# Will this change to a Trainium2 kernel pass its check?

The kernel runs 3 model parts in a row (olmo, olmoed, whisper) on the 8 cores of one Trainium2 chip. It is written with Tile and Bass and kept as a source tree under src/, which a build step joins into one file. The check builds it, runs it in the instruction-level simulator with the race detector on, and compares the outputs with a reference. The source before the change passes.

## The change

~~~diff
--- a/src/common/arena.py
+++ b/src/common/arena.py
@@ -35,18 +35,20 @@
     def __init__(self, arena, index, banks, stream, credits):
         self.arena, self.tc, self.nc, self.consts = arena, arena.tc, arena.nc, arena.consts
         self.index, self.banks, self.axis = index, dict(zip("UV", banks)), AXIS_X
-        self.stream, self.credits, self.line = stream, credits, arena.line
+        self.stream, self.credits = stream, credits
     def sb(self, name, shape, dtype=BF16):
         return self.arena.sb(f"{name}.{self.index}", shape, dtype)
     def bank(self, which, shape, dtype=F32):
         return self.arena.bank(self.banks[which], shape, dtype)
-    def close(self, i=0):
-        part = self.line.exchange.parts[i]
-        self.line.exchange.close(i)
-        for name, tile in part.items():
-            if name in self.credits:
-                probe = self.arena.sb("probe", [1, 1], F32)
-                self.stream.allow(self.credits[name], self.nc.gpsimd.tensor_copy(probe[:], first(tile)))
+    @property
+    def phase(self):
+        return self.arena.line.phase
+    def close(self, name):
+        tile = self.phase[name]
+        self.phase.close(name)
+        if name in self.credits:
+            probe = self.arena.sb("probe", [1, 1], F32)
+            self.stream.allow(self.credits[name], self.nc.gpsimd.tensor_copy(probe[:], first(tile)))
 def first(tile):
     ap = tile[:1]
     while len(ap.shape) > 2:
--- a/src/common/exchange.py
+++ b/src/common/exchange.py
@@ -2,31 +2,28 @@
 ROWS = "R p f -> S p R f"
 ON_ROWS = "R p f -> S (R p) f"
 SPREAD = "R t S c -> S t R c"
-class Exchange:
+class Phase:
     def __init__(self, tc, parts):
-        self.parts, self.incs, self.left = parts, [0] * len(parts), len(parts)
-        outs = [t[:] for part in parts for t in part.values()]
+        self.parts, self.incs, self.left = parts, dict.fromkeys(parts, 0), set(parts)
+        outs = [t[:] for tiles in parts.values() for t in tiles]
         self.context = tc.collective(replica_groups=GROUPS, shared_outs=outs, sems=len(parts))
         self.handle = self.context.__enter__()
+        self.sems = dict(zip(parts, self.handle.sems))
     def __getitem__(self, name):
-        return next(part[name] for part in self.parts if name in part)
-    def _send(self, name, out, mine, **pattern):
-        i = next(i for i, part in enumerate(self.parts) if name in part)
-        self.incs[i] += self.handle.remote_dma_broadcast_einops(out, mine, remote_sem=self.handle.sems[i], **pattern)
-    def gather(self, name, mine, pattern):
-        self._send(name, self[name][:], mine, repeat=pattern)
+        return self.parts[name][0]
+    def gather(self, name, mine, pattern, i=0):
+        self.incs[name] += self.handle.remote_dma_broadcast_einops(self.parts[name][i][:], mine, remote_sem=self.sems[name], repeat=pattern)
     def spread(self, name, mine, pattern, rows):
-        self._send(name, self[name][:rows], mine, rearrange=pattern)
-    def close(self, i=0):
-        self.handle.wait_inc(self.handle.sems[i], self.incs[i], acquire=[t[:] for t in self.parts[i].values()])
-        self.left -= 1
+        self.incs[name] += self.handle.remote_dma_broadcast_einops(self[name][:rows], mine, remote_sem=self.sems[name], rearrange=pattern)
+    def close(self, name):
+        self.handle.wait_inc(self.sems[name], self.incs[name], acquire=[t[:] for t in self.parts[name]])
+        self.left.remove(name)
         if not self.left:
             self.context.__exit__(None, None, None)
 class Line:
     def __init__(self, tc):
-        self.tc, self.exchange = tc, None
-    def expect(self, *parts):
-        assert self.exchange is None or not self.exchange.left, "the last exchange is still open"
-        self.exchange = Exchange(self.tc, parts)
-        return self.exchange
+        self.tc, self.phase = tc, None
+    def open(self, parts):
+        assert self.phase is None or not self.phase.left, f"still open: {self.phase.left}"
+        self.phase = Phase(self.tc, parts)
 
--- a/src/common/heads.py
+++ b/src/common/heads.py
@@ -15,6 +15,8 @@
     for k in range(16):
         nc.tensor.matmul(bank[:], hT[:, k, :], w[k], start=k == 0, stop=k == 15)
     w.done()
+def parts(lane, pages):
+    return [[lane.sb("ss_all", [CORES * 2 * len(pages), P], F32)]] + [[lane.arena.sb(p, [P, CORES, 2 * P])] for p in pages]
 class Heads:
     def __init__(self, lane, cfg, tables, kT, values):
         self.lane, self.cfg, self.tables, self.kT, self.values = lane, cfg, tables, kT, values
@@ -45,16 +47,15 @@
         nc.tensor.matmul(rows[:], self.ss[:], c.ident32[:], start=True, stop=True)
         mine = lane.sb("ss_rows", [2 * n, P], F32)
         nc.scalar.copy(mine[:], rows[:])
-        x = lane.line.exchange
-        x.gather("ss", mine[:], ON_ROWS)
-        lane.close()
+        x, ss = lane.phase, self.names[0]
+        x.gather(ss, mine[:], ON_ROWS)
+        lane.close(ss)
         qT = self.turn("qT", [self.rot[g][:, h, :] for g in range(n) for h in range(2)])
         self.qT = lane.sb("qT", [P, 2 * n, P])
         nc.vector.tensor_copy(self.qT[:], qT[:])
         yield 500, self.cfg.gap
         total = self.bank("row", [P, 2 * n])
-        nc.tensor.matmul(total[:], x["ss"][:], c.pick[2 * n][:], start=True, stop=True)
-        lane.line.expect(*({f"mix{g}": lane.arena.sb(p, [P, CORES, 2 * P])} for g, p in enumerate(self.mix_pages)))
+        nc.tensor.matmul(total[:], x[ss][:], c.pick[2 * n][:], start=True, stop=True)
         f, self.scales = lane.sb("factors", [P, 2 * n], F32), lane.sb("scales", [P, 2, n], F32)
         inverse_root(lane, f[:], total[:], 2048, self.cfg.eps)
         if self.r is not None:
@@ -108,10 +109,10 @@
         nc.scalar.activation(recip[:], sums[:], ACT.Ln)
         nc.scalar.activation(recip[:], recip[:], ACT.Exp, scale=-1.0)
         nc.vector.tensor_tensor(mixT[:], mix[:], recip[:], op=ALU.mult)
-        x = lane.line.exchange
-        x.gather(f"mix{g}", mixT[:].rearrange("p h t -> p (h t)"), ROWS)
-        lane.close(g)
-        return x[f"mix{g}"][:].rearrange("p r (h t) -> p (r h) t", h=2)
+        x, name = lane.phase, self.names[1 + g]
+        x.gather(name, mixT[:].rearrange("p h t -> p (h t)"), ROWS)
+        lane.close(name)
+        return x[name][:].rearrange("p r (h t) -> p (r h) t", h=2)
     def out_project(self, g, heads, wo):
         y = self.bank(f"y{g}", [P, 2, P])
         for m in range(2):
@@ -119,9 +120,8 @@
                 self.nc.tensor.matmul(y[:, m, :], wo[k][:, m * P : (m + 1) * P], heads[:, k, :], start=k == 0, stop=k == 15)
         wo.done()
         return y
-    def run(self, x, w, mix_pages, r=None, before=None):
-        self.mix_pages, n = mix_pages, 2 * self.n
-        self.lane.line.expect({"ss": self.lane.sb("ss_all", [CORES * n, P], F32)})
+    def run(self, x, w, names, r=None, before=None):
+        self.names = names
         yield from self.project(x, w, r, before)
         yield from self.norm_factors()
         yield from self.weigh()
--- a/src/common/layout.py
+++ b/src/common/layout.py
@@ -2,7 +2,7 @@
 SLOT_BYTES = 8192
 SLOTS = 16
 FIXED = [("ident", 256), ("mask", 256), ("ones", 256), ("ones32", 512), ("ident32", 512), ("scalars", 32), ("probe", 32), ("pick_2", 32), ("pick_4", 32)]
-FIXED += [("vec_1", 128), ("vec_2", 352), ("mem_kT", 4608), ("mem_v", 3840)]
+FIXED += [("vec_1", 128), ("vec_2", 352), ("mem_kT", 4608), ("mem_v", 3840), ("sums_x", 768)]
 FIXED += [(f"{k}_{i}", 1024) for i in range(3) for k in ("cos_table", "sin_table")]
 FIXED += [("kT_1", 1024), ("kT_2", 512)] + [(f"values_{i}", 512) for i in range(3)] + [("own", 1024), ("own_out", 512), ("gates", 32)]
 ROT = [("rot_0", 1024), ("rot_1", 1024), ("qT", 1024)]
@@ -28,24 +28,24 @@
 ]
 SMALL = [
     [("ss_all", 512), ("rows_0", 512), ("rows_1", 512), ("ss", 32), ("factors", 32), ("scales", 32), ("top", 32), ("r", 32), ("factor", 32)],
-    [("rows_0", 512), ("all_sums", 768), ("top", 32), ("merge_top", 96), ("merge_sum", 96), ("merge_w", 160), ("merge_s", 160), ("merge_r", 96)],
+    [("rows_0", 512), ("top", 32), ("merge_top", 96), ("merge_sum", 96), ("merge_w", 160), ("merge_s", 160), ("merge_r", 96)],
 ]
 GLU = [("clamped", 1024), ("sig", 1024), ("pre", 1024), ("hid", 512), ("hidT_0", 512), ("hidT_1", 512)]
 PAGES = [
-    ["x_nat_0", "mix_all_0", "rs_out_0", "mix_all_2", "rs_out_2", "nat_2", "rs_out_3"],
-    ["x_nat_1", "mix_all_1", "rs_out_1", "nat_0"],
-    ["y_all_0", "rs_in_0", "h_all_2"],
-    ["y_all_1", "rs_in_1", "nat_1"],
-    ["y2_all_0", "rs_in_2"],
-    ["y2_all_1", "out_all"],
+    ["x_nat_0", "mix_all_0", "rs_in_0", "rs_out_2", "nat_2", "rs_out_3"],
+    ["x_nat_1", "mix_all_1", "y2_all_0", "rs_in_2"],
+    ["y_all_0", "mix_all_2", "nat_0"],
+    ["y_all_1", "h_all_2"],
+    ["rs_in_1", "nat_1"],
+    ["y2_all_1"],
     [["xT_1"]],
     [],
-    ["hT_2", "x4T"],
+    ["rs_out_0", "hT_2", "rs_out_1", "x4T"],
 ]
 OVER_PAGES = {
-    1: [("mix_all_3", 4608), ("x_all_3", 3072), ("ln_t", 1920), ("ln_h", 1920), ("partials", 5440)],
-    6: [("bias_v", 640), ("q_self", 960), ("q_cross", 960), ("own_3", 768), ("rs_in_3", 4096)],
-    8: [("cos_raw", 384), ("sin_raw", 384), ("gain_rows", 2048), ("vec_rows_1", 256), ("vec_rows_2", 256), ("bias_cv", 640)],
+    1: [("mix_all_3", 4608), ("x_all_c", 3072), ("x_all_m", 3072), ("partials", 5440), ("sums_c", 768), ("sums_m", 768)],
+    6: [("bias_v", 640), ("q_self", 960), ("q_cross", 960), ("own_3", 768), ("ln_t", 1920), ("ln_h", 1920), ("vec_rows_2", 256)],
+    8: [("cos_raw", 384), ("sin_raw", 384), ("gain_rows", 2048), ("vec_rows_1", 256), ("bias_cv", 640)],
 }
 def build_plan():
     plan = {}
--- a/src/common/norms.py
+++ b/src/common/norms.py
@@ -14,19 +14,20 @@
     row = lane.sb(f"row_{tile}", [1, P], F32)
     nc.scalar.copy(row[:], total[:])
     return row
-def own_part(lane, page, tile=0):
-    return {f"own{tile}": lane.arena.sb(page, [P, CORES, 2 * P]), f"rows{tile}": lane.sb(f"rows_{tile}", [CORES, P], F32)}
-def send_own(lane, own, squares, tile=0):
-    x = lane.line.exchange
-    x.gather(f"own{tile}", own[:].rearrange("p m t -> p (m t)"), ROWS)
-    x.gather(f"rows{tile}", square_row(lane, squares, tile)[:], ON_ROWS)
-    lane.close(tile)
-    return x[f"own{tile}"][:].rearrange("p r (m t) -> p (r m) t", m=2), x[f"rows{tile}"]
-def send_scaled(lane, y, gain, tile=0):
+def own_part(lane, page, row):
+    return [lane.arena.sb(page, [P, CORES, 2 * P]), lane.sb(f"rows_{row}", [CORES, P], F32)]
+def send_own(lane, name, own, squares, tile=0):
+    x = lane.phase
+    x.gather(name, own[:].rearrange("p m t -> p (m t)"), ROWS)
+    x.gather(name, square_row(lane, squares, tile)[:], ON_ROWS, 1)
+    lane.close(name)
+    every, rows = x.parts[name]
+    return every[:].rearrange("p r (m t) -> p (r m) t", m=2), rows
+def send_scaled(lane, name, y, gain, tile=0):
     yg = lane.sb(f"yg_{tile}", [P, 2, P])
     for m in range(2):
         lane.nc.vector.tensor_scalar(yg[:, m, :], y[:, m, :], gain[:, m : m + 1], None, op0=ALU.mult)
-    return send_own(lane, yg, y[:], tile)
+    return send_own(lane, name, yg, y[:], tile)
 def add_normed(lane, every, rows, eps, x):
     nc = lane.nc
     total = lane.bank("V", [P, P])
--- a/src/common/reduce.py
+++ b/src/common/reduce.py
@@ -1,14 +1,15 @@
 from src.common.consts import CORES, P
 from src.common.exchange import SPREAD
-def send_partials(lane, accs, mine, page, tokens=P):
-    nc = lane.nc
-    x = lane.line.expect({"partials": lane.arena.sb(page, [P, CORES, 256])})
+def partials_part(arena, page):
+    return [arena.sb(page, [P, CORES, 256])]
+def send_partials(lane, name, accs, mine, tokens=P):
+    nc, x = lane.nc, lane.phase
     flat = mine[:].rearrange("t s c -> t (s c)")
     for n, acc in enumerate(accs):
         (nc.vector.tensor_copy if n % 2 else nc.scalar.copy)(flat[:tokens, n * 512 : n * 512 + acc.shape[1]], acc[:tokens])
-    x.spread("partials", mine[:tokens], SPREAD, tokens)
-    lane.close()
-    return x["partials"]
+    x.spread(name, mine[:tokens], SPREAD, tokens)
+    lane.close(name)
+    return x[name]
 def sum_received(lane, every, tokens=P):
     y = lane.bank("U", [P, 2, tokens])
     for m in range(2):
--- a/src/olmo/config.py
+++ b/src/olmo/config.py
@@ -10,6 +10,6 @@
 GAP_FEED = 600
 GAP_SEND, GAP_SETTLE = 8500, 8500
 CREDIT = 16
-CREDITS = {"own0": 9}
-SETTLE_CREDITS = {"partials": 2, "own0": 4}
+CREDITS = {"y_0": 9}
+SETTLE_CREDITS = {"sum_0": 2, "y2_0": 4}
 
--- a/src/olmo/stages.py
+++ b/src/olmo/stages.py
@@ -1,9 +1,9 @@
 from src.common.consts import CORES, P
 from src.common.glu import glu
-from src.common.heads import Heads
+from src.common.heads import Heads, parts
 from src.common.norms import add_normed, own_part, send_scaled
 from src.common.order import chain
-from src.common.reduce import send_partials, sum_received
+from src.common.reduce import partials_part, send_partials, sum_received
 from src.common.transpose import to_channels, to_natural
 from src.olmo import config
 def load_x(arena, w, g):
@@ -16,16 +16,19 @@
         self.x = arena.sb("xT_1", [P, 16, 2 * P])
     def tile(self, g):
         return self.x[:, :, g * P : (g + 1) * P]
+    def parts(self):
+        lane = self.lane
+        heads = parts(lane, ("mix_all_0", "mix_all_1"))
+        return dict(zip(("ss", "mix_0", "mix_1"), heads)) | {f"y_{g}": own_part(lane, f"y_all_{g}", g) for g in range(2)}
     def attend(self, nats, w, tables, values, aside):
         arena, lane, gain = self.arena, self.lane, "olmo_g_a2"
         turn = lambda g: to_channels(arena, config.TURN_BANKS, nats[g], self.tile(g))
         yield from turn(0)
         heads = Heads(lane, config.HEADS, tables, arena.sb("kT_1", [P, 2, 2 * P]), values)
-        mixes = yield from heads.run(self.x, w, ("mix_all_0", "mix_all_1"), before=lambda g: g and chain(turn(1), aside))
-        lane.line.expect(own_part(lane, "y_all_0", 0), own_part(lane, "y_all_1", 1))
+        mixes = yield from heads.run(self.x, w, ("ss", "mix_0", "mix_1"), before=lambda g: g and chain(turn(1), aside))
         sent = []
         for g in range(2):
-            sent.append(send_scaled(lane, heads.out_project(g, mixes[g], w["o"]), self.vec[gain], g))
+            sent.append(send_scaled(lane, f"y_{g}", heads.out_project(g, mixes[g], w["o"]), self.vec[gain], g))
             yield 3500, config.GAP_OUT * g
         self.second = sent[1]
         add_normed(lane, *sent[0], config.EPS, self.tile(0))
@@ -39,13 +42,14 @@
     def feed(self, blocks, gap):
         self.accs = []
         yield from glu(self.arena, self.x, [lambda b=b: b for b in blocks], self.accs, gap=gap)
+    def parts(self, lane):
+        g = self.g
+        return {f"sum_{g}": partials_part(self.arena, f"rs_in_{g}"), f"y2_{g}": own_part(lane, f"y2_all_{g}", 0)}
     def send(self, lane):
-        self.received = send_partials(lane, self.accs, self.arena.sb(f"rs_out_{self.g}", [P, CORES, 256]), f"rs_in_{self.g}")
+        self.received = send_partials(lane, f"sum_{self.g}", self.accs, self.arena.sb(f"rs_out_{self.g}", [P, CORES, 256]))
         yield 0, config.GAP_SEND
     def settle(self, lane):
-        y = sum_received(lane, self.received)
-        lane.line.expect(own_part(lane, f"y2_all_{self.g}"))
-        sent = send_scaled(lane, y, self.vec["olmo_g_m2"])
+        sent = send_scaled(lane, f"y2_{self.g}", sum_received(lane, self.received), self.vec["olmo_g_m2"])
         yield 1800, config.GAP_SETTLE
         add_normed(lane, *sent, config.EPS, self.x)
         yield 300, 1000
--- a/src/olmoed/config.py
+++ b/src/olmoed/config.py
@@ -5,7 +5,7 @@
 LANE_BANKS = (6, 7)
 EXPERTS = 4
 GAP_SEND = 4000
-CREDITS = {"ss": 3, "mix0": 2, "own0": 26, "partials": 0}
+CREDITS = {"ss_2": 3, "mix_2": 2, "h": 26, "sum_2": 0}
 GAP = 300
 WAIT = 2700
 
--- a/src/olmoed/stages.py
+++ b/src/olmoed/stages.py
@@ -1,9 +1,9 @@
 import concourse.bass as bass
 from src.common.consts import ACT, ALU, CORES, F32, P
 from src.common.glu import glu
-from src.common.heads import Heads
+from src.common.heads import Heads, parts
 from src.common.norms import inverse_root, own_part, send_own
-from src.common.reduce import send_partials, sum_received
+from src.common.reduce import partials_part, send_partials, sum_received
 from src.olmoed import config, plan
 def scaled_input(arena, x, gain):
     h = arena.sb("hT_2", [P, 16, P])
@@ -33,19 +33,23 @@
         self.arena, self.lane, self.vec = arena, lane, vec
         self.weights = plan.attention_weights(stream, w)
         self.blocks = plan.expert_blocks(stream, w, config.EXPERTS)
+    def parts(self):
+        lane = self.lane
+        return dict(zip(("ss_2", "mix_2"), parts(lane, ("mix_all_2",)))) | {"h": own_part(lane, "h_all_2", 1)}
+    def late_parts(self):
+        return {"sum_2": partials_part(self.arena, "rs_in_2")}
     def attend(self, x, table, values, pid):
         arena, lane, nc, vec = self.arena, self.lane, self.lane.nc, self.vec
         h, kT = scaled_input(arena, x, vec["olmoed_g_a"]), arena.sb("kT_2", [P, 2, P])
         heads = Heads(lane, config.HEADS, [lambda: table], kT, values)
-        (mix,) = yield from heads.run(h, self.weights, ("mix_all_2",), input_factor(lane, x))
-        lane.line.expect(own_part(lane, "h_all_2"))
+        (mix,) = yield from heads.run(h, self.weights, ("ss_2", "mix_2"), input_factor(lane, x))
         y = heads.out_project(0, mix, self.weights["o"])
         self.own = own = arena.sb("own", [P, 2, P], F32)
         nc.vector.tensor_tensor(own[:], x[:, bass.ds(pid * 2, 2), :], y[:], op=ALU.add)
         h = lane.sb("yg_0", [P, 2, P])
         for m in range(2):
             nc.vector.tensor_scalar(h[:, m, :], own[:, m, :], vec["olmoed_g_m"][:, m : m + 1], None, op0=ALU.mult)
-        self.h, self.rows = send_own(lane, h, own[:])
+        self.h, self.rows = send_own(lane, "h", h, own[:])
         yield 3500, config.GAP_SEND
     def experts(self, gates):
         arena, lane = self.arena, self.lane
@@ -56,7 +60,7 @@
         yield from glu(arena, self.h, self.blocks, self.accs, r, lambda u: factor[:, u // 2 : u // 2 + 1], gap=config.GAP)
     def send(self):
         lane = self.lane
-        self.received = send_partials(lane, self.accs, self.arena.sb("rs_out_2", [P, CORES, 256]), "rs_in_2")
+        self.received = send_partials(lane, "sum_2", self.accs, self.arena.sb("rs_out_2", [P, CORES, 256]))
         yield 0, 3500
     def settle(self):
         y = sum_received(self.lane, self.received)
--- a/src/schedule.py
+++ b/src/schedule.py
@@ -52,17 +52,27 @@
             made.append(table(2))
             yield 300, 0
         first = olmo.Layer(arena, lane(0, olmo_config.LANE_BANKS, olmo_config.CREDITS), vec)
+        line = arena.line
+        line.open(first.parts())
         side = weave(first.attend(x_nat, weights, [lambda: table(0), lambda: table(1)], values[:2], aside()), memory.fill())
         a, b = (olmo.TokenTile(first, g) for g in range(2))
+        def open_next():
+            line.open(a.parts(lanes[0]) | block.parts() | b.parts(lanes[1]))
+            yield 300, 0
         lanes = [lane(i, olmo_config.SETTLE_BANKS, c) for i, c in enumerate((olmo_config.SETTLE_CREDITS, {}))]
-        finish(weave(a.feed(blocks, olmo_config.GAP_FEED), chain(first.attend_second(), side or ())))
+        lanes = [lane(i, olmo_config.SETTLE_BANKS, c) for i, c in enumerate((olmo_config.SETTLE_CREDITS, {}))]
+        feed = a.feed(blocks, olmo_config.GAP_FEED)
+        finish(weave(feed, chain(first.attend_second(), open_next(), side or ())))
         side = weave(chain(a.send(lanes[0]), a.settle(lanes[0])), b.feed(blocks, 0))
         finish(weave(block.attend(a.x, made[0], values[2:], pid), side))
         pause = lambda: iter([(olmoed_config.WAIT, 0)])
         stores = [olmo.store(arena, t, g, outs[0], (6, 7)) for g, t in enumerate((a, b))]
         last = whisper.Block(arena, lane(1, whisper_config.BANKS, whisper_config.CREDITS), stream, w3, vec3)
         last.load()
-        side = chain(b.send(lanes[1]), pause(), b.settle(lanes[1]), *stores)
+        def open_last():
+            line.open(block.late_parts() | last.first_parts())
+            yield 300, 0
+        side = chain(b.send(lanes[1]), pause(), b.settle(lanes[1]), open_last(), *stores)
         finish(weave(block.experts(gates), side))
         whisper_plan.add_vectors(vec3, w3, whisper_plan.own_columns(nc.sync))
         vec3.load(nc.sync)
@@ -73,6 +83,7 @@
         nat = arena.sb("nat_2", [P, 2048])
         warm = warmth(arena, 5, made[0][0][:].rearrange("p h a e -> p (h a e)"))
         weave(last.enter(mine), warm)
+        line.open(last.parts())
         side = chain(to_natural(arena, (4,), last.input, nat), warm)
         weave(last.attend(), side)
         nc.scalar.dma_start(out=outs[1], in_=nat[:])
--- a/src/whisper/block.py
+++ b/src/whisper/block.py
@@ -1,11 +1,11 @@
 from src.common.consts import F32, P
 from src.whisper import config as c
 from src.whisper import plan
-from src.whisper.cross import cross_attention, expect_partials, merge
-from src.whisper.ffn import feed, finish, split_own
-from src.whisper.norm import expect_own, layer_norm, send_own
+from src.whisper.cross import cross_attention, merge, merge_part
+from src.whisper.ffn import feed, finish, parts, split_own
+from src.whisper.norm import layer_norm, own_part, send_own
 from src.whisper.project import accumulate, add_own
-from src.whisper.selfattn import expect_heads, project_heads, self_attention
+from src.whisper.selfattn import heads_part, project_heads, self_attention
 class Block:
     def __init__(self, arena, lane, stream, w, vec):
         self.arena, self.lane, self.nc, self.stream, self.w = arena, lane, arena.nc, stream, w
@@ -15,6 +15,7 @@
         at = plan.own_columns(self.nc.sync)
         self.wt = {k: s.k_tiles(w[f"w_{k}"]) for k in ("q", "k", "v")}
         self.wt["o"] = plan.self_out(s, w["w_o"], at)
+        self.slot = s.scratch([P, 16, 256])
         self.wt["cq"] = s.k_tiles(w["w_cq"])
         self.wt["co"] = plan.cross_out(s, w["w_co"], at)
         self.wt |= {k: s.k_tiles(w[f"w_{k}"]) for k in ("up", "down")}
@@ -25,46 +26,46 @@
         nc.sync.dma_start(out=self.bias_v[:], in_=self.w["b_v"].partition_broadcast(P))
         for q in (self.q_self, self.q_cross):
             nc.gpsimd.memset(q[:], 0.0)
-    def send(self, x):
-        x, self.sums = send_own(self.lane, x)
+    def first_parts(self):
+        return {"x": own_part(self.lane, "x4T", P, "sums_x")}
+    def parts(self):
+        arena, out = self.arena, {"heads": heads_part(self.arena), "merge": merge_part(self.arena)}
+        return out | {k: own_part(self.lane, f"x_all_{k}", c.T, f"sums_{k}") for k in ("c", "m")} | parts(self.slot[0])
+    def send(self, name, x):
+        x, self.sums = send_own(self.lane, name, x)
         self.x = x[:, : c.KT, : c.T]
         return x
-    def send_own(self):
+    def send_own(self, name):
         x = self.lane.sb("x", [P, 2, c.T])
         self.nc.vector.tensor_copy(x[:], self.own[:])
-        self.send(x)
+        self.send(name, x)
     def enter(self, mine):
-        expect_own(self.lane, "x4T", P)
-        self.input = self.send(mine)
+        self.input = self.send("x", mine)
         self.own = self.arena.sb("own_3", [P, 2, c.T], F32)
         self.nc.vector.tensor_copy(self.own[:], mine[:, :, : c.T])
         yield 300, 3000
     def attend(self):
         lane, nc, v = self.lane, self.nc, self.vec
-        expect_heads(lane)
         h = layer_norm(lane, self.x, self.sums, v("g_a"), v("b_a"))
         yield 300, 2400
         heads = yield from self_attention(lane, h, self.wt, {"q": v("b_q"), "k": v("b_k")}, self.bias_v, self.q_self, (0, 1, 2, 3, 7))
         y = yield from project_heads(lane, heads, self.wt["o"])
-        expect_own(lane, "x_all_3", c.T)
         for k in ("q", "k", "v"):
             self.wt[k].done()
         add_own(nc, self.own, y, v("b_o"))
-        self.send_own()
+        self.send_own("c")
         yield 1500, 3000
     def cross(self, memory):
         lane, v = self.lane, self.vec
-        expect_partials(lane)
         h = layer_norm(lane, self.x, self.sums, v("g_c"), v("b_c"))
         yield 300, 2400
         partial = yield from cross_attention(lane, h, self.wt["cq"], v("b_cq"), self.q_cross, memory)
         mixed = yield from merge(lane, partial)
-        expect_own(lane, "x_all_3", c.T)
         y = lane.bank("U", [P, 2, c.T])
         accumulate(self.nc, y, [(self.wt["co"][k], mixed[:, k, :]) for k in range(c.KT)])
         self.wt["co"].done()
         add_own(self.nc, self.own, y, v("b_co"))
-        self.send_own()
+        self.send_own("m")
         yield 2000, 3000
     def feed(self, out):
         lane, v = self.lane, self.vec
--- a/src/whisper/config.py
+++ b/src/whisper/config.py
@@ -11,5 +11,5 @@
 BANKS = (6, 7)
 MEMORY_BANKS = (6, 7)
 PARTS = ((0, 128), (128, 128), (256, 64))
-CREDITS = {"sums": 4, "heads": 1, "partials": 1}
+CREDITS = {"x": 5, "heads": 1, "c": 4, "merge": 1}
 
--- a/src/whisper/cross.py
+++ b/src/whisper/cross.py
@@ -43,14 +43,14 @@
     nc.vector.tensor_copy(partial[:, :WORDS].bitcast(BF16).rearrange("t (h e) -> t h e", h=c.HEADS), out[:])
     yield 5000, 0
     return partial
-def expect_partials(lane):
-    lane.line.expect({"partials": lane.arena.sb("partials", [c.T, CORES, WORDS + 2 * c.HEADS], F32)})
+def merge_part(arena):
+    return [arena.sb("partials", [c.T, CORES, WORDS + 2 * c.HEADS], F32)]
 def merge(lane, partial):
     nc, T, arena, H = lane.nc, c.T, lane.arena, c.HEADS
-    x = lane.line.exchange
-    every = x["partials"]
-    x.gather("partials", partial[:], ROWS)
-    lane.close()
+    x = lane.phase
+    every = x["merge"]
+    x.gather("merge", partial[:], ROWS)
+    lane.close("merge")
     yield 0, 3000
     pairs = every[:].rearrange("t (g b) w -> t g b w", b=2)
     sums, low = pairs[:, :, :, WORDS : WORDS + H], pairs[:, :, :, WORDS + H :]
--- a/src/whisper/ffn.py
+++ b/src/whisper/ffn.py
@@ -3,6 +3,8 @@
 from src.common.reduce import send_partials
 from src.whisper import config as c
 HID = 5
+def parts(slot):
+    return {"sum_3": [slot[:, :CORES, :]], "out": [slot[: c.T, CORES:, :]]}
 def hidden(lane, h, w, bias):
     nc, out = lane.nc, lane.arena.bank(4, [P, HID, c.T])
     for f in range(HID):
@@ -23,7 +25,7 @@
         for n, a in enumerate(accs):
             nc.tensor.matmul(a[:], hid[:, f, :], w["down"][f][:, n * 512 : n * 512 + a.shape[1]], start=f == 0, stop=f == HID - 1)
     w["down"].done()
-    every = send_partials(lane, accs, mine, "rs_in_3", c.T)
+    every = send_partials(lane, "sum_3", accs, mine, c.T)
     yield 5000, 3500
     return every
 def split_own(lane, own, bias):
@@ -36,7 +38,7 @@
     return high, low
 def finish(lane, every, terms, out):
     nc, T, ident = lane.nc, c.T, lane.consts.ident
-    x = lane.line.expect({"out": lane.arena.sb("out_all", [T, CORES, 256])})
+    x = lane.phase
     y = lane.bank("U", [T, 256])
     for r in range(CORES):
         nc.tensor.matmul(y[:], ident[:T, :T], every[:T, r, :], start=r == 0, stop=False)
@@ -46,6 +48,6 @@
     nat = lane.sb("nat", [T, 256])
     nc.vector.tensor_copy(nat[:], y[:])
     x.gather("out", nat[:], ROWS)
-    lane.close()
+    lane.close("out")
     nc.sync.dma_start(out=out, in_=x["out"][:, : c.OWNERS, :].rearrange("t r c -> t (r c)"))
 
--- a/src/whisper/norm.py
+++ b/src/whisper/norm.py
@@ -1,11 +1,11 @@
 from src.common.consts import ACT, ALU, CORES, F32, P
 from src.common.exchange import ON_ROWS, ROWS
 from src.whisper import config as c
-def expect_own(lane, page, tokens):
-    lane.line.expect({"x": lane.arena.sb(page, [P, CORES, 2 * tokens]), "sums": lane.sb("all_sums", [CORES, 2 * c.T], F32)})
-def send_own(lane, x):
-    nc, T, exchange = lane.nc, c.T, lane.line.exchange
-    exchange.gather("x", x[:].rearrange("p m t -> p (m t)"), ROWS)
+def own_part(lane, page, tokens, sums):
+    return [lane.arena.sb(page, [P, CORES, 2 * tokens]), lane.arena.sb(sums, [CORES, 2 * c.T], F32)]
+def send_own(lane, name, x):
+    nc, T, phase = lane.nc, c.T, lane.phase
+    phase.gather(name, x[:].rearrange("p m t -> p (m t)"), ROWS)
     sq = lane.sb("squares", [P, 2, T], F32)
     nc.scalar.activation(sq[:], x[:, :, :T], ACT.Square)
     total = lane.bank("V", [1, 2, T])
@@ -14,9 +14,10 @@
             nc.tensor.matmul(total[:, i, :], ones[:, :1], src[:, m, :T], start=m == 0, stop=m == 1)
     sums = lane.sb("sums", [1, 2 * T], F32)
     nc.scalar.copy(sums[:], total[:].rearrange("o i t -> o (i t)"))
-    exchange.gather("sums", sums[:], ON_ROWS)
-    lane.close()
-    return exchange["x"][:].rearrange("p r (m t) -> p (r m) t", m=2), exchange["sums"]
+    phase.gather(name, sums[:], ON_ROWS, 1)
+    lane.close(name)
+    every, sums = phase.parts[name]
+    return every[:].rearrange("p r (m t) -> p (r m) t", m=2), sums
 def layer_norm(lane, x, sums, gain, bias):
     nc, T, half = lane.nc, c.T, c.KT // 2
     share = lane.sb("share", [c.OWNERS, P], F32)
--- a/src/whisper/selfattn.py
+++ b/src/whisper/selfattn.py
@@ -41,16 +41,16 @@
     for rows, which, n in ((slice(0, 64), slice(0, 5, 2), 3), (slice(64, 128), slice(1, 4, 2), 2)):
         nc.vector.tensor_tensor(heads[rows, :n, :], mix[rows, which, :], inverse[rows, which, :], op=ALU.mult)
     return heads
-def expect_heads(lane):
-    lane.line.expect({"heads": lane.arena.sb("mix_all_3", [P, CORES, 3 * c.T])})
+def heads_part(arena):
+    return [arena.sb("mix_all_3", [P, CORES, 3 * c.T])]
 def lane0(arena, name, shape, dtype=None):
     return arena.sb(f"{name}.0", shape, dtype) if dtype else arena.sb(f"{name}.0", shape)
 def project_heads(lane, heads, wo):
     T = c.T
-    x = lane.line.exchange
+    x = lane.phase
     every = x["heads"]
     x.gather("heads", heads[:].rearrange("p i t -> p (i t)"), ROWS)
-    lane.close()
+    lane.close("heads")
     yield 500, 3000
     steps = [(wo[0][:n, i, g], every[:n, 2 * g, i * T : (i + 1) * T]) for g in range(c.GROUPS) for i, (_, n) in enumerate(c.PARTS)]
     y = lane.bank("U", [P, 2, T])
~~~

## Review

The diff reorders PAGES and OVER_PAGES in src/common/layout.py and moves many tiles to other pages. The first question is how build_plan turns these lists into byte offsets and which tiles then share bytes.

~~~text
$ cat -n src/common/layout.py | sed -n '1,80p'
1	PAGE = 4096
2	SLOT_BYTES = 8192
3	SLOTS = 16
4	FIXED = [("ident", 256), ("mask", 256), ("ones", 256), ("ones32", 512), ("ident32", 512), ("scalars", 32), ("probe", 32), ("pick_2", 32), ("pick_4", 32)]
5	FIXED += [("vec_1", 128), ("vec_2", 352), ("mem_kT", 4608), ("mem_v", 3840)]
6	FIXED += [(f"{k}_{i}", 1024) for i in range(3) for k in ("cos_table", "sin_table")]
7	FIXED += [("kT_1", 1024), ("kT_2", 512)] + [(f"values_{i}", 512) for i in range(3)] + [("own", 1024), ("own_out", 512), ("gates", 32)]
8	ROT = [("rot_0", 1024), ("rot_1", 1024), ("qT", 1024)]
9	HEADS = [("pT_0", 512), ("pT_1", 1024), ("mixT_0", 512), ("mixT_1", 512)]
10	TILE = lambda g: [(f"{n}_{g}", 512) for n in ("yg", "sq", "row")]
11	NORM = [("log", 512), ("rbc", 256), ("part0", 1024), ("part1", 1024)]
12	LANES = [
13	    [
14	        ROT + [("rope_a", 1024), ("rope_b", 1024)],
15	        ROT + [("ss_rows", 512)],
16	        ROT + HEADS + [("probs_0", 512), ("probs_1", 1024)],
17	        ROT + HEADS + [("recip_0", 1024), ("recip_1", 1024)],
18	        TILE(0) + TILE(1) + NORM,
19	        [("sq_a", 1024), ("sq_b", 1024)],
20	        [("kT", 576), ("v", 640), ("shifted", 1920), ("weights", 960), ("weightsT", 960), ("inverse", 1920)],
21	        [("cross_0", 1536), ("cross_1", 1536), ("cross_2", 1536), ("crossT_0", 1152), ("crossT_1", 1152), ("partial", 704)],
22	    ],
23	    [
24	        TILE(0) + NORM,
25	        [("heads", 576), ("x", 384), ("squares", 768), ("sums", 768), ("share", 512), ("mean", 384), ("var", 384), ("inv", 384), ("hid_T", 960), ("high", 384), ("low", 384), ("nat", 512)],
26	        [("even", 2560), ("odd", 2560), ("mixed", 1920)],
27	    ],
28	]
29	SMALL = [
30	    [("ss_all", 512), ("rows_0", 512), ("rows_1", 512), ("ss", 32), ("factors", 32), ("scales", 32), ("top", 32), ("r", 32), ("factor", 32)],
31	    [("rows_0", 512), ("all_sums", 768), ("top", 32), ("merge_top", 96), ("merge_sum", 96), ("merge_w", 160), ("merge_s", 160), ("merge_r", 96)],
32	]
33	GLU = [("clamped", 1024), ("sig", 1024), ("pre", 1024), ("hid", 512), ("hidT_0", 512), ("hidT_1", 512)]
34	PAGES = [
35	    ["x_nat_0", "mix_all_0", "rs_out_0", "mix_all_2", "rs_out_2", "nat_2", "rs_out_3"],
36	    ["x_nat_1", "mix_all_1", "rs_out_1", "nat_0"],
37	    ["y_all_0", "rs_in_0", "h_all_2"],
38	    ["y_all_1", "rs_in_1", "nat_1"],
39	    ["y2_all_0", "rs_in_2"],
40	    ["y2_all_1", "out_all"],
41	    [["xT_1"]],
42	    [],
43	    ["hT_2", "x4T"],
44	]
45	OVER_PAGES = {
46	    1: [("mix_all_3", 4608), ("x_all_3", 3072), ("ln_t", 1920), ("ln_h", 1920), ("partials", 5440)],
47	    6: [("bias_v", 640), ("q_self", 960), ("q_cross", 960), ("own_3", 768), ("rs_in_3", 4096)],
48	    8: [("cos_raw", 384), ("sin_raw", 384), ("gain_rows", 2048), ("vec_rows_1", 256), ("vec_rows_2", 256), ("bias_cv", 640)],
49	}
50	def build_plan():
51	    plan = {}
52	    def put(entries, at, suffix=""):
53	        for name, size in entries:
54	            plan[name + suffix] = (at, size)
55	            at += -(-size // 32) * 32
56	        return at
57	    at = put(FIXED + GLU, 0)
58	    for lane, groups in enumerate(LANES):
59	        at = put(SMALL[lane], at, f".{lane}")
60	        at = max(put(group, at, f".{lane}") for group in groups)
61	    for i, names in enumerate(PAGES):
62	        end = put(OVER_PAGES.get(i, ()), at)
63	        assert end <= at + PAGE * (len(PAGES) - i)
64	        for name in names:
65	            put([(name, PAGE)] if isinstance(name, str) else [(name[0], 2 * PAGE)], at)
66	        at += PAGE
67	    return plan, at
~~~

Every page starts 4096 bytes after the previous one; rs_out_0 joins hT_2 and x4T on page 8, and vec_rows_2 moves into page 6 and 7 with xT_1. From the src/schedule.py hunks: in which order do these writers run?

~~~text
$ cat -n src/schedule.py | sed -n '1,80p'
1	from src.common.arena import Arena, Lane
2	from src.common.consts import ENGINES, P
3	from src.common.order import chain, finish, warmth, weave
4	from src.common.rope import tables
5	from src.common.stream import Stream
6	from src.common.transpose import to_natural
7	from src.common.vectors import Vectors, load_all
8	from src.olmo import config as olmo_config
9	from src.olmo import plan as olmo_plan
10	from src.olmo import stages as olmo
11	from src.olmoed import config as olmoed_config
12	from src.olmoed import stages as olmoed
13	from src.whisper import block as whisper
14	from src.whisper import config as whisper_config
15	from src.whisper import memory as whisper_memory
16	from src.whisper import plan as whisper_plan
17	ORDERED = {ENGINES.PE, ENGINES.Activation, ENGINES.DVE, ENGINES.Pool, ENGINES.SP}
18	def load_rope(arena, w1, w2):
19	    raw = [arena.sb(n, [P, 3, 64]) for n in ("cos_raw", "sin_raw")]
20	    gains = arena.sb("gain_rows", [1, 2, 512])
21	    loads = []
22	    for i, (w, part) in enumerate(((w1, slice(0, 2)), (w2, slice(2, 3)))):
23	        loads += [(t[:, part, :], w[k].rearrange("(g p) e -> p g e", p=P)) for k, t in zip(("cos", "sin"), raw)]
24	        loads += [(gains[:, i, 256 * j : 256 * (j + 1)], w[k].unsqueeze(0)) for j, k in enumerate(("g_qn", "g_kn"))]
25	    load_all(arena.tc, arena.nc.scalar, loads, [*raw, gains], "rope")
26	    return lambda i: tables(arena, i, 5, gains[:, i // 2, :], *(t[:, i, :] for t in raw))
27	def run(tc, ins, outs):
28	    nc = tc.nc
29	    layers = {n: {k.removeprefix(n + "_"): v for k, v in ins.items() if k.startswith(n + "_")} for n in ("olmo", "olmoed", "whisper")}
30	    w1, w2, w3 = layers.values()
31	    with tc.manual_schedule(engines=ORDERED):
32	        arena = Arena(tc)
33	        stream, vec, vec3 = Stream(arena), Vectors(arena, 1), Vectors(arena, 2)
34	        pid = nc.vector.partition_id()
35	        x_nat = [olmo.load_x(arena, w1, 0)]
36	        table = load_rope(arena, w1, w2)
37	        lane = lambda i, banks, credits: Lane(arena, i, banks, stream, credits)
38	        weights = olmo_plan.attention_weights(stream, w1)
39	        memory = whisper_memory.Memory(arena, stream, w3, vec)
40	        blocks = olmo_plan.glu_blocks(stream, w1)
41	        block = olmoed.Block(arena, lane(0, olmoed_config.LANE_BANKS, olmoed_config.CREDITS), stream, w2, vec)
42	        stream.allow(3)
43	        x_nat.append(olmo.load_x(arena, w1, 1))
44	        for name, src in (("olmo_g_a2", w1["g_a2"]), ("olmo_g_m2", w1["g_m2"]), ("olmoed_g_a", w2["g_a"]), ("olmoed_g_m", w2["g_m"]), ("whisper_b_ck", w3["b_ck"])):
45	            vec.add(name, src)
46	        gates = arena.sb("gates", [P, olmoed_config.EXPERTS])
47	        vec.load(nc.sync, [(gates, w2["gates"]), (memory.bias, w3["b_cv"].partition_broadcast(P))])
48	        stream.allow(olmo_config.CREDIT - 3)
49	        values, made = [arena.sb(f"values_{i}", [P, 256]) for i in range(3)], []
50	        def aside():
51	            vec.flip(5)
52	            made.append(table(2))
53	            yield 300, 0
54	        first = olmo.Layer(arena, lane(0, olmo_config.LANE_BANKS, olmo_config.CREDITS), vec)
55	        side = weave(first.attend(x_nat, weights, [lambda: table(0), lambda: table(1)], values[:2], aside()), memory.fill())
56	        a, b = (olmo.TokenTile(first, g) for g in range(2))
57	        lanes = [lane(i, olmo_config.SETTLE_BANKS, c) for i, c in enumerate((olmo_config.SETTLE_CREDITS, {}))]
58	        finish(weave(a.feed(blocks, olmo_config.GAP_FEED), chain(first.attend_second(), side or ())))
59	        side = weave(chain(a.send(lanes[0]), a.settle(lanes[0])), b.feed(blocks, 0))
60	        finish(weave(block.attend(a.x, made[0], values[2:], pid), side))
61	        pause = lambda: iter([(olmoed_config.WAIT, 0)])
62	        stores = [olmo.store(arena, t, g, outs[0], (6, 7)) for g, t in enumerate((a, b))]
63	        last = whisper.Block(arena, lane(1, whisper_config.BANKS, whisper_config.CREDITS), stream, w3, vec3)
64	        last.load()
65	        side = chain(b.send(lanes[1]), pause(), b.settle(lanes[1]), *stores)
66	        finish(weave(block.experts(gates), side))
67	        whisper_plan.add_vectors(vec3, w3, whisper_plan.own_columns(nc.sync))
68	        vec3.load(nc.sync)
69	        last.prepare()
70	        finish(block.send())
71	        vec3.flip(0)
72	        mine = block.settle()
73	        nat = arena.sb("nat_2", [P, 2048])
74	        warm = warmth(arena, 5, made[0][0][:].rearrange("p h a e -> p (h a e)"))
75	        weave(last.enter(mine), warm)
76	        side = chain(to_natural(arena, (4,), last.input, nat), warm)
77	        weave(last.attend(), side)
78	        nc.scalar.dma_start(out=outs[1], in_=nat[:])
79	        weave(chain(last.cross(memory), last.feed(outs[2])), warm)
80	        arena.close()
~~~

The earlier layout lines put vec_rows_2 at byte 7168 of page 6 after the change, being 640+960+960+768+1920+1920. Who takes vec_rows, the page 8 tiles and the stream's scratch, and where is weave defined?

~~~text
$ grep -rnE 'vec_rows|def weave|def chain|def finish|def scratch|\.scratch\(|hT_2|rs_out|"xT_1"|"nat|nat_|SLOTS|ln_t|ln_h|gain_rows|add_vectors' src
src/olmoed/stages.py:9:    h = arena.sb("hT_2", [P, 16, P])
src/olmoed/stages.py:59:        self.received = send_partials(lane, self.accs, self.arena.sb("rs_out_2", [P, CORES, 256]), "rs_in_2")
src/whisper/norm.py:32:    t, h = lane.arena.sb("ln_t", [P, c.KT, T]), lane.arena.sb("ln_h", [P, c.KT, T])
src/whisper/plan.py:12:def add_vectors(vec, w, at):
src/whisper/memory.py:13:        self.parts = [stream.scratch([P, c.KT // 2, c.FRAMES]) for _ in range(2)]
src/whisper/ffn.py:18:    mine = arena.sb("rs_out_3", [P, CORES, 256])
src/whisper/ffn.py:37:def finish(lane, every, terms, out):
src/whisper/ffn.py:46:    nat = lane.sb("nat", [T, 256])
src/schedule.py:20:    gains = arena.sb("gain_rows", [1, 2, 512])
src/schedule.py:67:        whisper_plan.add_vectors(vec3, w3, whisper_plan.own_columns(nc.sync))
src/schedule.py:73:        nat = arena.sb("nat_2", [P, 2048])
src/common/arena.py:6:from src.common.layout import SLOT_BYTES, SLOTS, build_plan
src/common/arena.py:27:        assert i < SLOTS
src/common/stream.py:3:from src.common.layout import SLOT_BYTES, SLOTS
src/common/stream.py:19:        self.next, self.owner = 0, [None] * SLOTS
src/common/stream.py:21:        self.loaded = [self.tc.alloc_semaphore(f"loaded{i}") for i in range(SLOTS)]
src/common/stream.py:23:        owner = self.owner[self.next % SLOTS]
src/common/stream.py:33:        i = self.next % SLOTS
src/common/stream.py:48:    def scratch(self, shape):
src/common/order.py:1:def weave(main, side=None):
src/common/order.py:12:def finish(side):
src/common/order.py:15:def chain(*stages):
src/common/consts.py:32:        nc.scalar.preload_act_table_set("natural_log_exp_and_others")
src/common/vectors.py:15:        self.rows = self.arena.sb(f"vec_rows_{self.group}", [P, P], BF16)
src/common/layout.py:3:SLOTS = 16
src/common/layout.py:25:        [("heads", 576), ("x", 384), ("squares", 768), ("sums", 768), ("share", 512), ("mean", 384), ("var", 384), ("inv", 384), ("hid_T", 960), ("high", 384), ("low", 384), ("nat", 512)],
src/common/layout.py:35:    ["x_nat_0", "mix_all_0", "rs_out_0", "mix_all_2", "rs_out_2", "nat_2", "rs_out_3"],
src/common/layout.py:36:    ["x_nat_1", "mix_all_1", "rs_out_1", "nat_0"],
src/common/layout.py:38:    ["y_all_1", "rs_in_1", "nat_1"],
src/common/layout.py:41:    [["xT_1"]],
src/common/layout.py:43:    ["hT_2", "x4T"],
src/common/layout.py:46:    1: [("mix_all_3", 4608), ("x_all_3", 3072), ("ln_t", 1920), ("ln_h", 1920), ("partials", 5440)],
src/common/layout.py:48:    8: [("cos_raw", 384), ("sin_raw", 384), ("gain_rows", 2048), ("vec_rows_1", 256), ("vec_rows_2", 256), ("bias_cv", 640)],
src/olmo/stages.py:10:    nat = arena.sb(f"x_nat_{g}", [P, 2048])
src/olmo/stages.py:16:        self.x = arena.sb("xT_1", [P, 16, 2 * P])
src/olmo/stages.py:43:        self.received = send_partials(lane, self.accs, self.arena.sb(f"rs_out_{self.g}", [P, CORES, 256]), f"rs_in_{self.g}")
src/olmo/stages.py:53:    nat = arena.sb(f"nat_{g}", [P, 2048])
~~~

src/schedule.py puts block.experts with both stores (line 66) before vec3.load (line 68) and last.prepare (line 69). The grep shows vec_rows allocated at src/common/vectors.py:15. Which engines and waits order the load into vec_rows_2, and which semaphore does it use?

~~~text
$ cat -n src/common/vectors.py | sed -n '1,60p'
1	from src.common.consts import BF16, F32, P
2	class Vectors:
3	    def __init__(self, arena, group):
4	        self.arena, self.group, self.at, self.next, self.pieces = arena, group, {}, 0, []
5	    def add(self, name, src):
6	        n, first = src.shape[0], self.next
7	        full = n // P
8	        if full:
9	            self.pieces.append((slice(first, first + full), P, src[: full * P].rearrange("(k p) -> k p", p=P)))
10	        if n % P:
11	            self.pieces.append((slice(first + full, first + full + 1), n % P, src[full * P :].rearrange("(k p) -> k p", k=1)))
12	        self.next += -(-n // P)
13	        self.at[name] = (first, self.next)
14	    def load(self, queue, also=()):
15	        self.rows = self.arena.sb(f"vec_rows_{self.group}", [P, P], BF16)
16	        self.arena.nc.gpsimd.memset(self.rows[:], 0.0)
17	        loads = [(self.rows[rows, :n], src) for rows, n, src in self.pieces] + [(t[:], src) for t, src in also]
18	        load_all(self.arena.tc, queue, loads, [self.rows, *(t for t, _ in also)], f"vectors_{self.group}")
19	    def flip(self, bank):
20	        nc, arena = self.arena.nc, self.arena
21	        t = arena.bank(bank, [P, P], BF16)
22	        nc.tensor.transpose(t[:], self.rows[:], arena.consts.ident[:])
23	        self.columns = arena.sb(f"vec_{self.group}", [P, self.next], F32)
24	        nc.vector.tensor_copy(self.columns[:], t[:, : self.next])
25	    def __getitem__(self, name):
26	        a, b = self.at[name]
27	        return self.columns[:, a:b]
28	def load_all(tc, queue, loads, tiles, name):
29	    sem = tc.alloc_semaphore(name)
30	    with tc.tile_critical(name=name, done={(sem, 16 * len(loads)): [t[:] for t in tiles]}):
31	        for dst, src in loads:
32	            queue.dma_start(out=dst, in_=src).then_inc(sem, 16)
~~~

The diff takes last.load()'s new stream.scratch at src/whisper/block.py between the w_o and w_cq tiles. The grep shows scratch at src/common/stream.py:48. When is such a slot freed and who waits for it before it is filled?

~~~text
$ cat -n src/common/stream.py | sed -n '1,80p'
1	from collections import deque
2	from concourse import mybir
3	from src.common.layout import SLOT_BYTES, SLOTS
4	SLOT = SLOT_BYTES // 2
5	ROW = 512
6	class Weights:
7	    def __init__(self, stream, uses):
8	        self.stream, self.views, self.uses = stream, [], uses
9	    def __getitem__(self, k):
10	        while k >= len(self.views):
11	            self.stream.queue.popleft()()
12	        return self.views[k]
13	    def done(self):
14	        self.uses -= 1
15	        self.stream.pump()
16	class Stream:
17	    def __init__(self, arena):
18	        self.arena, self.nc, self.tc = arena, arena.nc, arena.tc
19	        self.next, self.owner = 0, [None] * SLOTS
20	        self.queue, self.gate, self.credit = deque(), None, 0
21	        self.loaded = [self.tc.alloc_semaphore(f"loaded{i}") for i in range(SLOTS)]
22	    def free(self):
23	        owner = self.owner[self.next % SLOTS]
24	        return owner is None or owner.uses <= 0
25	    def pump(self):
26	        while self.queue and self.credit > 0 and self.free():
27	            self.credit -= 1
28	            self.queue.popleft()()
29	    def allow(self, count, behind=None):
30	        self.credit, self.gate = count, behind
31	        self.pump()
32	    def take(self, weights):
33	        i = self.next % SLOTS
34	        self.next += 1
35	        assert self.owner[i] is None or self.owner[i].uses <= 0, f"slot {i} is taken before its last reader"
36	        self.owner[i] = weights
37	        return i, self.arena.slot(i)
38	    def load(self, weights, pieces):
39	        i, slot = self.take(weights)
40	        with self.tc.tile_critical(name=f"load{self.next}", done={(self.loaded[i], 16 * len(pieces)): [slot[:]]}) as section:
41	            for view, src in pieces:
42	                self.nc.sync.dma_start(out=view(slot), in_=src).then_inc(self.loaded[i], 16)
43	        if self.gate is not None:
44	            info = mybir.DependencyInfo(mybir.DependencyClass.Sync, mybir.DependencyReason.DATA)
45	            self.tc.add_manual_dep(section, self.gate.ins.name, info, reason="the stream pauses for an exchange")
46	            self.gate = None
47	        return slot
48	    def scratch(self, shape):
49	        out = Weights(self, 1)
50	        view = lambda t: t[:, : shape[1] * shape[2]].rearrange("p (a b) -> p a b", a=shape[1])
51	        self.queue.append(lambda: out.views.append(view(self.take(out)[1])))
52	        return out
53	    def k_tiles(self, ws, cols=None, first=0, count=None, uses=1, width=None):
54	        ws = ws if isinstance(ws, list) else [ws]
55	        count = count or ws[0].shape[0] // 128
56	        cols = cols or slice(0, width or ws[0].shape[1])
57	        width = cols.stop - cols.start
58	        total = width * len(ws)
59	        out, per_slot = Weights(self, uses), SLOT // total
60	        def start(j, n):
61	            pieces = []
62	            for i, w in enumerate(ws):
63	                for c in range(0, width, ROW if width > 2 * ROW else width):
64	                    e = min(c + ROW, width) if width > 2 * ROW else width
65	                    src = w[first + 128 * j : first + 128 * (j + n), cols.start + c : cols.start + e].rearrange("(j p) c -> p j c", p=128)
66	                    view = lambda t, a=i * width + c, b=i * width + e: t[:, : n * total].rearrange("p (j c) -> p j c", j=n)[:, :, a:b]
67	                    pieces.append((view, src))
68	            slot = self.load(out, pieces)
69	            out.views += [slot[:, k * total : (k + 1) * total] for k in range(n)]
70	        for j in range(0, count, per_slot):
71	            self.queue.append(lambda j=j: start(j, min(per_slot, count - j)))
72	        return out
~~~

The diff now opens several tiles long before use through arena.sb in src/common/arena.py. How does sb place a tile?

~~~text
$ cat -n src/common/arena.py | sed -n '1,60p'
1	from contextlib import ExitStack
2	from math import prod
3	import concourse.bass as bass
4	from src.common.consts import AXIS_X, BF16, F32, P, Consts
5	from src.common.exchange import Line
6	from src.common.layout import SLOT_BYTES, SLOTS, build_plan
7	BANK_BYTES = 2048
8	SIZES = {BF16: 2, F32: 4}
9	class Arena:
10	    def __init__(self, tc):
11	        self.tc, self.nc = tc, tc.nc
12	        self.plan, self.ring_at = build_plan()
13	        self.stack = ExitStack()
14	        self.sbuf = self.stack.enter_context(tc.tile_pool(name="sbuf", bufs=1))
15	        self.psum = self.stack.enter_context(tc.tile_pool(name="psum", bufs=1, space=bass.MemoryType.PSUM))
16	        self.made, self.line = 0, Line(tc)
17	        self.consts = Consts(self)
18	    def _tile(self, pool, name, shape, dtype, offset):
19	        self.made += 1
20	        name = f"{name.replace('.', '_l')}_{self.made}"
21	        return pool.tile(shape, dtype, name=name, tag=name, offset=offset)
22	    def sb(self, name, shape, dtype=BF16):
23	        at, size = self.plan[name]
24	        assert prod(shape[1:]) * SIZES[dtype] <= size, (name, shape)
25	        return self._tile(self.sbuf, name, shape, dtype, at)
26	    def slot(self, i):
27	        assert i < SLOTS
28	        return self._tile(self.sbuf, f"slot{i}", [P, SLOT_BYTES // 2], BF16, self.ring_at + i * SLOT_BYTES)
29	    def bank(self, n, shape, dtype=F32, banks=1):
30	        assert prod(shape[1:]) * SIZES[dtype] <= banks * BANK_BYTES, shape
31	        return self._tile(self.psum, f"bank{n}", shape, dtype, n * BANK_BYTES)
32	    def close(self):
33	        self.stack.close()
34	class Lane:
35	    def __init__(self, arena, index, banks, stream, credits):
36	        self.arena, self.tc, self.nc, self.consts = arena, arena.tc, arena.nc, arena.consts
37	        self.index, self.banks, self.axis = index, dict(zip("UV", banks)), AXIS_X
38	        self.stream, self.credits, self.line = stream, credits, arena.line
39	    def sb(self, name, shape, dtype=BF16):
40	        return self.arena.sb(f"{name}.{self.index}", shape, dtype)
41	    def bank(self, which, shape, dtype=F32):
42	        return self.arena.bank(self.banks[which], shape, dtype)
43	    def close(self, i=0):
44	        part = self.line.exchange.parts[i]
45	        self.line.exchange.close(i)
46	        for name, tile in part.items():
47	            if name in self.credits:
48	                probe = self.arena.sb("probe", [1, 1], F32)
49	                self.stream.allow(self.credits[name], self.nc.gpsimd.tensor_copy(probe[:], first(tile)))
50	def first(tile):
51	    ap = tile[:1]
52	    while len(ap.shape) > 2:
53	        ap = ap[:, 0]
54	    return ap[:, :1]
~~~

vec_rows_2 is taken at src/schedule.py line 68 behind both stores. Hazards: source tiles reused inside a long phase, semaphore counts, slot ownership of the scratch, bytes of early-opened tiles. Where does the library define collective, broadcast and wait_inc?

~~~text
$ grep -rnE 'def (collective|remote_dma_broadcast_einops|remote_dma_broadcast|wait_inc|_?enter|_?exit)\b|shared_outs|class .*Collective|local_sem' lib/concourse
(library or docs, not printed)
~~~

The scratch slot is given no done() in the diff and take in src/common/stream.py asserts that an owner has no uses left. Which calls in src/whisper enqueue slots and which release them?

~~~text
$ grep -rnE 'k_tiles|self_out|cross_out|\.done\(\)|self\.slot|uses=|scratch|s\.load|range\(c\.|^(D|T|KT|GROUPS|HEADS|OWNERS|FRAMES|PARTS)\b' src
src/olmoed/config.py:4:HEADS = HeadsConfig(eps=EPS, scale=0.088388348, gap=6500, gap_mix=4500, banks=BANKS)
src/olmoed/plan.py:6:    return {"qk": stream.k_tiles([w["w_q"], w["w_k"]]), "v": stream.k_tiles(w["w_v"]), "o": stream.k_tiles(w["w_o"])}
src/olmoed/plan.py:8:    loads = [[stream.k_tiles(w[k][e]) for k in EXPERTS] for e in range(count)]
src/whisper/selfattn.py:15:    for j in range(c.KT):
src/whisper/selfattn.py:20:    for j in range(c.HEADS):
src/whisper/selfattn.py:30:    flip(arena, banks[4], [e[:, j, :] for j in range(c.HEADS)], eT[:], nc.scalar.copy)
src/whisper/selfattn.py:34:    for j in range(c.HEADS):
src/whisper/selfattn.py:55:    steps = [(wo[0][:n, i, g], every[:n, 2 * g, i * T : (i + 1) * T]) for g in range(c.GROUPS) for i, (_, n) in enumerate(c.PARTS)]
src/whisper/selfattn.py:58:    wo.done()
src/whisper/cross.py:11:    wq.done()
src/whisper/cross.py:36:    for j in range(c.HEADS + 1):
src/whisper/cross.py:73:        for g in range(c.GROUPS):
src/whisper/cross.py:79:        for k in range(c.KT // 2):
src/whisper/config.py:3:T = 96
src/whisper/config.py:4:D = 1280
src/whisper/config.py:5:KT = 10
src/whisper/config.py:6:OWNERS = 5
src/whisper/config.py:7:HEADS = 5
src/whisper/config.py:8:GROUPS = 4
src/whisper/config.py:9:FRAMES = 768
src/whisper/config.py:13:PARTS = ((0, 128), (128, 128), (256, 64))
src/whisper/project.py:6:        for k in range(c.KT):
src/whisper/plan.py:18:    return stream.k_tiles(w)
src/whisper/plan.py:19:def self_out(stream, w, at):
src/whisper/plan.py:27:def cross_out(stream, w, at):
src/whisper/plan.py:28:    return stream.k_tiles(w[:, bass.ds(at, 256)], width=256)
src/whisper/plan.py:30:    return [stream.k_tiles(mem, None, 384 * s, 3) for s in range(2)]
src/whisper/memory.py:13:        self.parts = [stream.scratch([P, c.KT // 2, c.FRAMES]) for _ in range(2)]
src/whisper/memory.py:14:        self.wck, self.wcv = (stream.k_tiles(w[k]) for k in ("w_ck", "w_cv"))
src/whisper/memory.py:29:                w.done()
src/whisper/memory.py:34:                for k in range(c.KT):
src/whisper/memory.py:40:        wck.done()
src/whisper/memory.py:43:            for k in range(c.KT):
src/whisper/memory.py:48:        wcv.done()
src/whisper/memory.py:50:            p.done()
src/whisper/block.py:16:        self.wt = {k: s.k_tiles(w[f"w_{k}"]) for k in ("q", "k", "v")}
src/whisper/block.py:17:        self.wt["o"] = plan.self_out(s, w["w_o"], at)
src/whisper/block.py:18:        self.wt["cq"] = s.k_tiles(w["w_cq"])
src/whisper/block.py:19:        self.wt["co"] = plan.cross_out(s, w["w_co"], at)
src/whisper/block.py:20:        self.wt |= {k: s.k_tiles(w[f"w_{k}"]) for k in ("up", "down")}
(58 lines in all)
~~~

The scratch takes one of 16 slots and gets no done(); whisper queues cq, co, up and down behind it. The library grep pointed to lib/concourse/tile_rust.pyi lines 672 and 828. What do collective entry, waits and source release order there?

~~~text
$ cat -n lib/concourse/tile_rust.pyi | sed -n '805,884p'
(library or docs, not printed)
~~~

The diff gives collective one semaphore per part, seven in the second phase, and nests unrelated reuse of source tiles inside. Where does the Tile library limit sems or hold the sources of a send?

~~~text
$ grep -rnE 'def wait_inc|def collective|acquire=|shared_outs|sems:|sems =|len\(sems|overlap.*out' lib/concourse/tile_rust.pyi
(library or docs, not printed)
~~~

src/schedule.py line 59 keeps a side that weave returned and line 60 runs block.attend with it; rs_out_0 and hT_2 now share page 8. Does weave run its main generator, a.send with a.settle, to its end before hT_2 is taken?

~~~text
$ cat -n src/common/order.py | sed -n '1,40p'
1	def weave(main, side=None):
2	    budget = 0
3	    for _, gap in main:
4	        budget += gap
5	        while side is not None and budget > 0:
6	            step = next(side, None)
7	            if step is None:
8	                side = None
9	            else:
10	                budget -= max(step[0], 150)
11	    return side
12	def finish(side):
13	    for _ in side or ():
14	        pass
15	def chain(*stages):
16	    for stage in stages:
17	        yield from stage
18	def warmth(arena, bank, data):
19	    while True:
20	        out = arena.bank(bank, [data.shape[0], data.shape[1]])
21	        arena.nc.tensor.matmul(out[:], arena.consts.ident[:], data, start=True, stop=True)
22	        yield 400, 0
~~~

weave runs its main to the end, so a.send and a.settle precede hT_2. The tile_rust.pyi lines did not show the rule for sends in an open collective; lib/concourse/kernels/custom_comms/integration.py line 7088 defines collective. What does it state on open sends?

~~~text
$ cat -n lib/concourse/kernels/custom_comms/integration.py | sed -n '7088,7167p'
(library or docs, not printed)
~~~

The integration.py lines describe another entry point and do not show the rule for open sends; it stays open. Bytes: bias_v, q_self, q_cross, own_3, ln_t and ln_h (640+960+960+768+1920+1920) end at 7168, so vec_rows_2 ends at 7424, below 8192. Does the changed kernel pass its check?

## Verdict

1. The change opens four groups of outputs early, with one semaphore per part, and moves pages.
2. Before, each exchange opened its outputs shortly before use. Now x4T on page 8 opens between b.settle and the stores, ahead of vec3.load. On page 8, vec_rows_2 would lie under x4T until flip(0). It now lies on pages 6 and 7 at bytes 7168 to 7424, and its xT_1 predecessor ends with the stores (src/schedule.py 65-68). No tile of prepare or ln reaches it. Closed.
3. rs_out_0 joins hT_2 on page 8. weave runs its main generator to its end (src/common/order.py 3-11), so a.send and a.settle precede scaled_input. Closed for trace order.
4. The second group has distinct pages 0 to 5, and rows_1 for h beside rows_0 for y2_0. Closed.
5. The scratch is never released, but the queue behind it holds cq, co, up and down, likely six slots of 16. Likely closed.
6. Semaphores: each part has its own, so a count is met by its own sends. The number allowed was not read.
7. Open, and the heaviest: mix_all_0 and mix_all_1 are allocated over x_nat_0 and x_nat_1 before attend transposes those. The entry likely waits for these readers, which likely need nothing behind it. Reuse of send sources inside an open group is also open. Both likely come out ordered.

Forecast: passes.

## The check

~~~text
tile_stack_olmo_olmoed_whisper.py: 30 modules, 1356 lines
Relative error of output 0 in the simulator: 5.906e-03
Relative error of output 1 in the simulator: 6.335e-03
Relative error of output 2 in the simulator: 7.388e-03
1 passed
~~~

## What the pass rests on

The check passed. The order x_nat to mix_all proved harmless in this run, without showing which rule covers it. The placement of vec_rows_2 off page 8 is the guard to remove: does the kernel fail with it back beside x4T?

open_last takes x4T on page 8 before vec3.load takes vec_rows_2, which flip(0) reads before last.enter sends into x4T. Pages 6 and 7 keep the two apart. Placed back on page 8 at bytes 3072 to 3328, vec_rows_2 lies inside the 4096 bytes of x4T and must wait for the release of x4T, whose readers come later on ordered engines. The scheduler should find vec_rows_2 waiting for a tile slot for ever and refuse the build.

~~~diff
--- a/src/common/layout.py
+++ b/src/common/layout.py
@@ -44,8 +44,8 @@
 ]
 OVER_PAGES = {
     1: [("mix_all_3", 4608), ("x_all_c", 3072), ("x_all_m", 3072), ("partials", 5440), ("sums_c", 768), ("sums_m", 768)],
-    6: [("bias_v", 640), ("q_self", 960), ("q_cross", 960), ("own_3", 768), ("ln_t", 1920), ("ln_h", 1920), ("vec_rows_2", 256)],
-    8: [("cos_raw", 384), ("sin_raw", 384), ("gain_rows", 2048), ("vec_rows_1", 256), ("bias_cv", 640)],
+    6: [("bias_v", 640), ("q_self", 960), ("q_cross", 960), ("own_3", 768), ("ln_t", 1920), ("ln_h", 1920)],
+    8: [("cos_raw", 384), ("sin_raw", 384), ("gain_rows", 2048), ("vec_rows_1", 256), ("vec_rows_2", 256), ("bias_cv", 640)],
 }
 def build_plan():
     plan = {}
~~~

Likely a deadlock at the build: Tile's scheduler should report the tile slot of vec_rows_2 waiting for the release of x4T, and the eight cores should never run.

~~~text
tile_stack_olmo_olmoed_whisper.py: 30 modules, 1356 lines
E   concourse.bass_interp.DeadlockException: Deadlock detected!
E   Tile vec_rows_2_411_2426 (needed by I-2427, InstMemset from src/common/vectors.py:16) is waiting for a slot of tag 'vec_rows_2_411' (without tag= or offset=, a tile's tag is its name) of pool 'sbuf' (bufs=1); live tiles on the bytes of that tag's free slots: x4T_385_2241.
E   If tiles on the same bytes must be live at the same time, give one of them other bytes, for example with offset= or a larger ring window.
Core 0 deadlocked waiting for tile slot vec_rows_2_411_2426 (space=SB, bytes=32768, tag=Some("vec_rows_2_411_sbuf_97")) in I-2427
(cores stuck: [0]; every core's waits and its program are in check.log)
1 failed
~~~

## Why

In src/schedule.py, open_last now takes x4T on page 8 before vec3.load takes vec_rows_2, whose rows vec3.flip(0) reads before last.enter fills x4T. The changed src/common/layout.py places vec_rows_2 at bytes 7168 to 7424 from the start of page 6, away from x4T, and this version passed. The try that only put vec_rows_2 back on page 8 deadlocked at the build: the memset at src/common/vectors.py:16 waited for a slot while x4T was live on those bytes. The runs do not isolate why taking mix_all_0 and mix_all_1 over x_nat_0 and x_nat_1 before attend is harmless. To carry away: vec_rows_2 and x4T held when they lay on different bytes, or on shared bytes with x4T taken after flip(0), and failed on shared bytes with x4T taken first.

Read before the verdict: src/common/layout.py:1-80, src/schedule.py:1-80, src/common/vectors.py:1-60, src/common/stream.py:1-80, src/common/arena.py:1-60, lib/concourse/tile_rust.pyi:805-884, src/common/order.py:1-40, lib/concourse/kernels/custom_comms/integration.py:7088-7167.
